# Will this change to a Trainium2 kernel pass its check?

The kernel runs 3 model parts in a row (pe, gru, lumina) on the 8 cores of one Trainium2 chip. It is written with Tile and Bass and kept as a source tree under src/, which a build step joins into one file. The check builds it, runs it in the instruction-level simulator with the race detector on, and compares the outputs with a reference. The source before the change passes.

## The change

~~~diff
--- a/src/common/banks.py
+++ b/src/common/banks.py
@@ -38,9 +38,9 @@
     ("mean", (3, 4), "l_qkv", "l_qkv", ()),
     ("l_v", (6, 7), "l_qkv", "l_qkv", ()),
     ("l_score", (0, 1, 2), "l_att", "l_att", ()),
-    ("l_max", (3, 4, 5), "l_att", "l_att", ()),
+    ("l_max", (3, 4, 6), "l_att", "l_att", ()),
     ("l_out", (3, 4, 5), "l_att", "l_att", ("l_max",)),
-    ("l_row", (6, 7), "l_att", "l_att", ()),
+    ("l_row", (7, 2), "l_att", "l_att", ("l_score",)),
     ("warm_att", (7,), "l_att", "l_att", ("l_row",)),
     ("early", (7,), "l_att", "l_att", ("l_row", "warm_att")),
     ("part", (0, 1, 2, 6), "l_wo", "l_wo", ()),
--- a/src/lumina/attention.py
+++ b/src/lumina/attention.py
@@ -2,7 +2,7 @@
 from src.common.names import ACT, AXIS, P
 from src.lumina.config import HEADS, SCALE, TILES, TOKENS
 BANKS_MAX, BANKS_ROW, BANKS_SCORE, BANKS_OUT = (banks.of(n) for n in ("l_max", "l_row", "l_score", "l_out"))
-def run(k, turns, v, beside, idle):
+def run(k, turns, v, beside, idle, spare):
     nc, sb = k.nc, k.sb
     maxima, rows, probs, done = {}, {}, {}, {}
     turns[2].hold(k.pe)
@@ -17,6 +17,7 @@
     for h in range(HEADS):
         copier = (k.act, k.act, k.dve)[h]
         rows[h] = copier, softmax.max_rows(k, sb.l_m2[:, 2 * h : 2 * h + 2], maxima[h], TILES, ring, sb.l_qa[64:65, h], copier)
+    spare()
     for h in range(HEADS):
         ps = sb.bank(BANKS_SCORE[h])
         k.pe.after(*rows[h])
--- a/src/lumina/layer.py
+++ b/src/lumina/layer.py
@@ -19,8 +19,8 @@
         self.turn = enter.spread_angles(k, self.batch)
     def make(self):
         self.mark = self.turn()
-def weigh_heads(k, turns, v, early):
-    mixed = attention.run(k, turns, v, early.seed, early.make)
+def weigh_heads(k, turns, v, early, spare):
+    mixed = attention.run(k, turns, v, early.seed, early.make, spare)
     early.keep()
     output.partials(k, mixed)
 def middle(k, x, idle, fill):
--- a/src/lumina/plan.py
+++ b/src/lumina/plan.py
@@ -70,7 +70,7 @@
 AFTER_TRUNK = ("l_recv", "l_h2all", "l_rsall", "l_u", "l_bgu", "l_PT", "l_lnr", "l_rl", "l_m2", "l_send", "l_x2", "l_x2b", "l_c", "l_sq2", "l_rstd", "l_h2", "l_hid", "l_sg", "l_y", "l_yn", "g_yT")
 def trunk_use(rows):
     return [row[0] for row in rows if row[0] not in AFTER_TRUNK]
-HEADS_USE = ("k_mats", "k_minus", "pe_y0", "g_hT", "g_w_o", "g_b_o", "g_yT", "l_qa", "l_ka", "l_va", "l_m2", "l_PT", "l_lnr", "l_rl", "l_mix", "l_w_o", "l_send", "l_recv")
+HEADS_USE = ("k_mats", "k_minus", "v_cols", "pe_x2", "pe_y0", "g_hT", "g_w_o", "g_b_o", "g_yT", "l_qa", "l_ka", "l_va", "l_m2", "l_PT", "l_lnr", "l_rl", "l_mix", "l_w_o", "l_send", "l_recv")
 MIDDLE_USE = ("k_mats", "k_eps", "v_cols", "w_dn_last", "pe_hid", "pe_x2", "pe_y0", "pe_y0n", "g_yT", "g_y1", "l_mod", "l_g2", "l_recv", "l_x2", "l_xT", "l_x2b", "l_c", "l_sq2", "l_rstd", "l_h2", "l_h2all", "l_rsall", "l_w_gate", "l_w_up", "l_sh2", "l_bgu")
 TAIL_USE = (
     "k_mats", "l_mod", "l_recv", "l_x2", "l_h2all", "l_rsall", "l_u", "l_bgu", "l_w_gate", "l_w_up", "l_w_down", "l_sg", "l_hid", "l_send", "l_y", "l_yn",
--- a/src/schedule.py
+++ b/src/schedule.py
@@ -41,10 +41,9 @@
         wide_rows, narrow_rows = (0, sb.pe_y0n[:, 0, 0:768], (k.act, wide)), (8, sb.pe_y0n[0:32, 1, 0:768], (k.act, narrow))
         k.x.to_first([y0.pieces(k, wide_rows, narrow_rows), y1.pieces(k, (4, sb.g_y1[0:32, 1], (k.act, last)))])
         turns, v = project.run(k, folded, angles.mark, ones, seventh.some)
-        mlp.output_chunk(k, y, 7, seventh.ps, seventh.mark)
     early = gru.Early(k, g)
     with passage(k, "heads", plan.HEADS_USE):
-        lumina.weigh_heads(k, turns, v, early)
+        lumina.weigh_heads(k, turns, v, early, lambda: mlp.output_chunk(k, y, 7, seventh.ps, seventh.mark))
     shifted = []
     def send_early():
         free = (k.act, k.act.n), (k.dve, k.dve.n)
~~~

## Review

The diff moves banks of l_max and l_row in src/common/banks.py and lets l_row share banks with l_score. Which banks does each row of that table hold, and what do the phase columns and the tuple of names mean?

~~~text
$ cat -n src/common/banks.py | sed -n '1,80p'
1	from src.common.stages import STAGES
2	ROWS = (
3	    ("tile", (0, 1), "start", "qkv", ()),
4	    ("q", (2,), "start", "qkv", ()),
5	    ("k", (3,), "start", "qkv", ()),
6	    ("pair", (4, 5), "start", "qkv", ()),
7	    ("v", (6,), "start", "qkv", ()),
8	    ("spare", (7,), "start", "qkv", ()),
9	    ("max", (0, 1, 2), "att", "att", ()),
10	    ("max_first", (1, 2, 3, 4), "att", "att", ("max",)),
11	    ("score", (3, 4, 5), "att", "att", ("max_first",)),
12	    ("out", (6, 7), "att", "att", ()),
13	    ("mod", (5,), "att", "att", ("score",)),
14	    ("own", (1, 2), "att", "att", ("max", "max_first")),
15	    ("wo0", (0,), "att", "att", ("max",)),
16	    ("norm0", (1, 2), "att", "att", ("max", "max_first", "own")),
17	    ("wo1", (0,), "wo", "wo", ()),
18	    ("norm1", (1, 2), "wo", "wo", ()),
19	    ("up0", (3, 4, 0, 1), "wo", "up", ("wo1", "norm1")),
20	    ("wo2", (5,), "wo", "wo", ()),
21	    ("norm2", (6, 7), "wo", "wo", ()),
22	    ("up", (2, 5, 6, 7), "up", "up", ()),
23	    ("down", (0, 1, 2, 3), "down", "down", ()),
24	    ("rows0", (4, 7), "gru_out", "gru_out", ()),
25	    ("gate_rx", (0, 1), "gru", "gru", ()),
26	    ("gate_z", (2, 3), "gru", "gru", ()),
27	    ("gate_h", (4,), "gru", "gru", ()),
28	    ("state", (5, 6), "down", "gru", ()),
29	    ("warm_gru", (7,), "gru", "gru", ()),
30	    ("shift", (7, 3), "gru", "gru", ("gate_z", "warm_gru")),
31	    ("angles", (1,), "gru", "gru", ("gate_rx",)),
32	    ("late", (1, 3), "gru", "gru_out", ("gate_rx", "gate_z", "shift", "angles")),
33	    ("norm_x", (0, 2), "gru_out", "l_in", ()),
34	    ("rows1_late", (5,), "gru_out", "l_in", ()),
35	    ("down_last", (5,), "l_in", "l_qkv", ("rows1_late",)),
36	    ("warm_in", (3,), "l_in", "l_in", ()),
37	    ("pack", (0, 1, 2), "l_qkv", "l_qkv", ()),
38	    ("mean", (3, 4), "l_qkv", "l_qkv", ()),
39	    ("l_v", (6, 7), "l_qkv", "l_qkv", ()),
40	    ("l_score", (0, 1, 2), "l_att", "l_att", ()),
41	    ("l_max", (3, 4, 5), "l_att", "l_att", ()),
42	    ("l_out", (3, 4, 5), "l_att", "l_att", ("l_max",)),
43	    ("l_row", (6, 7), "l_att", "l_att", ()),
44	    ("warm_att", (7,), "l_att", "l_att", ("l_row",)),
45	    ("early", (7,), "l_att", "l_att", ("l_row", "warm_att")),
46	    ("part", (0, 1, 2, 6), "l_wo", "l_wo", ()),
47	    ("sum", (7, 0), "l_wo", "l_wo", ("part",)),
48	    ("rows1_early", (2,), "l_wo", "l_wo", ("part",)),
49	    ("l_norm", (3, 4), "l_wo", "l_wo", ()),
50	    ("warm_wo2", (5,), "l_wo", "l_wo", ()),
51	    ("down_late", (5,), "l_wo", "l_wo", ("warm_wo2",)),
52	    ("shift2", (6,), "l_wo", "l_wo", ("part",)),
53	    ("rows0_late", (6,), "l_wo", "l_wo", ("part", "shift2")),
54	    ("gate", (0, 2), "l_ff", "l_ff", ()),
55	    ("gated", (1, 6), "l_ff", "l_ff", ()),
56	    ("part2", (3, 4, 5, 7), "l_down", "l_down", ()),
57	    ("sum2", (0, 6), "l_down", "l_down", ()),
58	    ("rows2", (1, 2, 3, 4), "l_down", "l_down", ("part2",)),
59	)
60	def checked(rows):
61	    stage, table = STAGES.index, {}
62	    for i, (name, banks, first, last, _) in enumerate(rows):
63	        for other, others, a, b, _ in rows[:i]:
64	            meet = stage(first) <= stage(b) and stage(a) <= stage(last) and set(banks) & set(others)
65	            assert not meet or other in rows[i][4], (other, name)
66	        table[name] = banks
67	    return table
68	TABLE = checked(ROWS)
69	def of(name):
70	    banks = TABLE[name]
71	    return banks[0] if len(banks) == 1 else banks
~~~

Each row gives name, banks, first and last stage, and permitted sharers. down_last (line 35) holds bank 5 until l_qkv, l_max leaves bank 5 for 6, l_out keeps 5, and l_row now meets l_score in bank 2. In src/lumina/attention.py, named by the diff, in what order are l_max, l_row, l_score and l_out taken, written and waited for around the new spare call?

~~~text
$ cat -n src/lumina/attention.py | sed -n '1,60p'
1	from src.common import banks, softmax
2	from src.common.names import ACT, AXIS, P
3	from src.lumina.config import HEADS, SCALE, TILES, TOKENS
4	BANKS_MAX, BANKS_ROW, BANKS_SCORE, BANKS_OUT = (banks.of(n) for n in ("l_max", "l_row", "l_score", "l_out"))
5	def run(k, turns, v, beside, idle):
6	    nc, sb = k.nc, k.sb
7	    maxima, rows, probs, done = {}, {}, {}, {}
8	    turns[2].hold(k.pe)
9	    k.pe.after(k.act, v)
10	    for h in range(HEADS):
11	        ps = sb.bank(BANKS_MAX[h])
12	        for t in range(TILES):
13	            inst = nc.tensor.matmul(ps[:, t * TOKENS : (t + 1) * TOKENS], lhsT=sb.l_qa[:, h, t * P : (t + 1) * P], rhs=sb.l_ka[:, h], start=True, stop=True)
14	        k.dve.after(k.pe, k.pe.mark(inst))
15	        maxima[h] = k.dve.mark(nc.vector.reduce_max(out=sb.l_m2[:, 2 * h : 2 * h + 2], in_=ps.rearrange("p (t n) -> p t n", t=TILES), axis=AXIS.X))
16	    ring = softmax.Pass(BANKS_ROW)
17	    for h in range(HEADS):
18	        copier = (k.act, k.act, k.dve)[h]
19	        rows[h] = copier, softmax.max_rows(k, sb.l_m2[:, 2 * h : 2 * h + 2], maxima[h], TILES, ring, sb.l_qa[64:65, h], copier)
20	    for h in range(HEADS):
21	        ps = sb.bank(BANKS_SCORE[h])
22	        k.pe.after(*rows[h])
23	        for t in range(TILES):
24	            inst = nc.tensor.matmul(ps[:, t * TOKENS : (t + 1) * TOKENS], lhsT=sb.l_ka[:, h, t * P : (t + 1) * P], rhs=sb.l_qa[:, h], start=True, stop=True)
25	        k.act.after(k.pe, k.pe.mark(inst))
26	        probs[h] = k.act.mark(nc.scalar.activation(out=sb.l_PT[:, h].rearrange("p t n -> p (t n)"), in_=ps, func=ACT.Exp, scale=SCALE))
27	    for h in range(HEADS):
28	        k.pe.after(k.dve, maxima[h])
29	        beside(h)
30	        for t in range(TILES):
31	            done[h] = softmax.value_unit(k, sb.bank(BANKS_OUT[h])[:, 0:TOKENS], sb.l_va[:, t, h], sb.l_PT[:, h, t], probs[h], t == 0, t == TILES - 1)
32	    idle()
33	    mixed = {}
34	    for group in ((0, 1), (2,)):
35	        slot = group[0] // 2
36	        for h in group:
37	            mine, sums = softmax.halves(h == 1)
38	            k.act.after(k.pe, done[h])
39	            inst = softmax.log(k, sb.l_lnr[mine, slot], sb.bank(BANKS_OUT[h])[sums, 0:TOKENS])
40	        k.act.chain(inst)
41	        rows = slice(0, 64 * len(group))
42	        k.dve.after(k.act, k.act.mark(softmax.inverse(k, sb.l_rl[rows, slot], sb.l_lnr[rows, slot])))
43	        for h in group:
44	            mine = softmax.halves(h == 1)[0]
45	            k.dve.after(k.pe, done[h])
46	            mixed[h] = k.dve.mark(nc.vector.tensor_mul(sb.l_mix[mine, h // 2], sb.bank(BANKS_OUT[h])[mine, 0:TOKENS], sb.l_rl[mine, slot]))
47	    return mixed
~~~

The table in src/common/banks.py shows the permitted sharers but not the moment of the chunk 7 accesses. The diff defers mlp.output_chunk out of src/schedule.py into attention. What stands in src/schedule.py before and after that call, and where is the object seventh made?

~~~text
$ cat -n src/schedule.py | sed -n '1,75p'
1	from concourse import mybir
2	from src.common import banks, tables
3	from src.common.results import Rows
4	from src.common.sections import passage
5	from src.common.warm import warm
6	from src.gru import layer as gru
7	from src.gru.output import rows as rows_of
8	from src.lumina import enter, fold, plan, project
9	from src.lumina import layer as lumina
10	from src.lumina import mlp as mlp_of_lumina
11	from src.pe import layer as pe
12	from src.pe import mlp
13	def run(k):
14	    with k.tc.manual_schedule(engines={mybir.EngineType.SP}):
15	        stages(k)
16	def stages(k):
17	    sb = k.sb
18	    y0, y0_last, y1 = Rows(k, "y0", 10, 768), Rows(k, "y0_last", 10, 256), Rows(k, "y1", 6, 768)
19	    y2 = [Rows(k, "y2a", 2, 768), Rows(k, "y2b", 2, 768)]
20	    with passage(k, "trunk", plan.trunk_use(sb.rows), (), (y0, y1)):
21	        y, entry, angles = pe.run(k)
22	        angles.spread(k)
23	        ones, folded, y0_rows = enter.blank(k), fold.Fold(k), mlp.RowsOf(k, y, banks.of("rows0"))
24	        weights = lumina.Late(k)
25	        g, late = gru.run(k, entry, weights.beside, folded, angles.make)
26	        x, free = enter.norm_and_send(k, g, late, lambda: y0_rows.turn(range(3)))
27	        weights.behind()
28	        folded.scale()
29	        folded.weights()
30	        last = rows_of(k, sb.l_xT[:, 0:6], (k.dve, x), banks.of("rows1_late"), sb.g_y1[:, 1], k.act)
31	        y0_rows.turn(range(3, 6))
32	        wide, narrow = y0_rows.copy(slice(0, 768))
33	        for line, mark in free:
34	            k.pe.after(line, mark)
35	        project.seed(k, folded, (0,))
36	        seventh = mlp.LateChunk(k, 7, banks.of("down_last"), [(k.act, last)])
37	        k.pe.after(k.act, narrow)
38	        project.seed(k, folded, (1,))
39	        enter.blank_rows(k)
40	        k.x.arrived(k.pool, "nall")
41	        wide_rows, narrow_rows = (0, sb.pe_y0n[:, 0, 0:768], (k.act, wide)), (8, sb.pe_y0n[0:32, 1, 0:768], (k.act, narrow))
42	        k.x.to_first([y0.pieces(k, wide_rows, narrow_rows), y1.pieces(k, (4, sb.g_y1[0:32, 1], (k.act, last)))])
43	        turns, v = project.run(k, folded, angles.mark, ones, seventh.some)
44	        mlp.output_chunk(k, y, 7, seventh.ps, seventh.mark)
45	    early = gru.Early(k, g)
46	    with passage(k, "heads", plan.HEADS_USE):
47	        lumina.weigh_heads(k, turns, v, early)
48	    shifted = []
49	    def send_early():
50	        free = (k.act, k.act.n), (k.dve, k.dve.n)
51	        mark = early.rows()
52	        shifted.append(mlp_of_lumina.shift_columns(k, free))
53	        k.x.arrived(k.pool, "att1")
54	        k.x.to_first([y1.pieces(k, (0, sb.g_y1[0:64, 0], mark))])
55	    with passage(k, "middle", plan.MIDDLE_USE, (y0, y1), (y0_last,)):
56	        sixth = mlp.LateChunk(k, 6, banks.of("down_late"))
57	        x2 = lumina.middle(k, x, send_early, sixth.some)
58	        mlp.output_chunk(k, y, 6, sixth.ps, sixth.mark)
59	        wide, narrow = mlp.late_rows(k, y, banks.of("rows0_late"))
60	        warm(k, banks.of("warm_wo2"), 5)
61	        k.x.arrived(k.pool, "h2b")
62	        y0_last.spread(k, (0, sb.pe_y0n[:, 0, 768:1024], (k.act, wide)), (8, sb.pe_y0n[0:32, 1, 768:1024], (k.act, narrow)))
63	        for out in (y0, y1):
64	            out.arrived(k, k.sp)
65	        k.x.arrived(k.sp, "h2b")
66	        tables.use(k, tables.SILU)
67	    y0.store(k, k.outs[0], slice(0, 768), (k.nc.sync,) * 2)
68	    y1.store(k, k.outs[1])
69	    with passage(k, "wide", (), (y0_last,)):
70	        y0_last.arrived(k, k.sp)
71	    y0_last.store(k, k.outs[0], slice(768, 1024))
72	    with passage(k, "tail", plan.TAIL_USE, y2[:1], y2[1:]):
73	        mlp_of_lumina.run(k, x2, shifted[0], lambda part, rows, *ready: k.x.to_first([y2[part].pieces(k, (0, rows, *ready))]))
74	        k.x.departed(k.pool, k.x.so_far())
75	        y2[0].arrived(k, k.sp)
~~~

Attention lines 10 to 31: l_max[2] moves to bank 6, l_row to 7 and 2, l_score[2] is bank 2, and l_out[2] stays in bank 5, after the k.pe waits on k.dve for rows[2] at line 22 and for maxima at line 28. Schedule line 36 builds chunk 7 and line 44 outputs it. Which engine reads seventh.ps in output_chunk of src/pe/mlp.py, what does it write, and what does it wait for?

~~~text
$ cat -n src/pe/mlp.py | sed -n '1,80p'
1	from src.common import banks, vectors
2	from src.common.names import ACT, ALU, P
3	from src.pe.config import FIRST, HIDDEN, KC, OWN
4	from src.pe.plan import DN_COLS
5	HC = HIDDEN // P
6	BANKS, BANKS_FIRST, BANKS_DOWN = banks.of("up"), banks.of("up0"), banks.of("down")
7	NOW = DN_COLS // P
8	def gelu(k, j, cols, ps):
9	    return k.nc.scalar.activation(out=k.sb.pe_hid[:, j, cols], in_=ps, func=ACT.Gelu_apprx_tanh, bias=vectors.col(k, "pe_b_up", j), scale=1.0)
10	def product(k, j, c, out, rhs, start):
11	    if j % 4 == 0 and c == 0:
12	        k.stream.wait(k.pe, f"w_up{j // 4}")
13	    w = k.sb.w_up[:, j // 4, c, (j % 4) * P : (j % 4 + 1) * P]
14	    return k.nc.tensor.matmul(out, lhsT=w, rhs=rhs[:, c], start=start, stop=(c == KC - 1), skip_group_check=True)
15	def first_outs(k, part):
16	    ps, each = k.sb.bank(BANKS_FIRST[part]), HC // 4
17	    return [(each * part + i, ps[:, i * FIRST : (i + 1) * FIRST]) for i in range(each)]
18	def first_part(k, part, ready):
19	    for pair in ready:
20	        k.pe.after(*pair)
21	    for i, (j, out) in enumerate(first_outs(k, part)):
22	        for c in range(KC):
23	            inst = product(k, j, c, out, k.sb.pe_h2a, i + c == 0)
24	    return k.pe.mark(inst)
25	def up(k, ready, parts):
26	    nc, sb = k.nc, k.sb
27	    act, early = {}, [(part, *out) for part in range(4) for out in first_outs(k, part)]
28	    def take_early():
29	        part, j, out = early.pop(0)
30	        k.act.after(k.pe, parts[part])
31	        gelu(k, j, slice(0, FIRST), out)
32	    for _ in range(HC // 4):
33	        take_early()
34	    k.pe.after(*ready)
35	    for j in range(HC):
36	        ps = sb.bank(BANKS[j % 4])[:, 0 : OWN - FIRST]
37	        k.pe.after(k.act, act.get(j - 4))
38	        for c in range(KC):
39	            inst = product(k, j, c, ps, sb.pe_h2, c == 0)
40	        k.act.after(k.pe, k.pe.mark(inst))
41	        act[j] = k.act.mark(gelu(k, j, slice(FIRST, OWN), ps))
42	        if early:
43	            take_early()
44	        if j % 4 == 3:
45	            k.up_done[j // 4] = k.pe.n
46	    return act
47	def move_residual(k, mark, cols):
48	    k.pool.after(k.dve, mark)
49	    bias = k.sb.v_bdls[:, :].unsqueeze(2).broadcast_to([P, KC, cols.stop - cols.start])
50	    k.x2_moved = k.pool.mark(k.nc.gpsimd.tensor_add(k.sb.pe_x2[:, :, cols], k.sb.pe_x2e[:, :, cols], bias))
51	def output_chunk(k, y, m, ps, mark):
52	    k.dve.after(k.pe, mark)
53	    y[m] = k.dve.mark(
54	        k.nc.vector.scalar_tensor_tensor(
55	            out=k.sb.pe_y0[:, m], in0=ps, scalar=vectors.col(k, "pe_ls_m", m), in1=k.sb.pe_x2[:, m], op0=ALU.mult, op1=ALU.add
56	        )
57	    )
58	def down(k, act, follow):
59	    nc, sb = k.nc, k.sb
60	    y = {}
61	    k.dve.after(k.pool, k.x2_moved)
62	    for m in range(NOW):
63	        ps = sb.bank(BANKS_DOWN[m % 4])[:, 0:OWN]
64	        k.pe.after(k.act, act[HC // 2])
65	        k.pe.after(k.dve, y.get(m - 4))
66	        for j in range(HC):
67	            if m == 0:
68	                k.pe.after(k.act, act[j])
69	                if j % 4 == 0:
70	                    k.stream.wait(k.pe, f"w_dn{j // 4}")
71	            inst = nc.tensor.matmul(ps, lhsT=sb.w_dn[:, j, m * P : (m + 1) * P], rhs=sb.pe_hid[:, j], start=(j == 0), stop=(j == HC - 1))
72	        output_chunk(k, y, m, ps, k.pe.mark(inst))
73	        follow(m, y[m])
74	    k.down_done = k.pe.n
75	    return y
76	class LateChunk:
77	    def __init__(self, k, m, bank, free=()):
78	        self.k, self.free, self.next = k, free, 0
79	        self.ps, self.cols = k.sb.bank(bank)[:, 0:OWN], slice((m - NOW) * P, (m - NOW + 1) * P)
80	    def some(self, count=HC):
~~~

Schedule line 43 passes seventh.some to project.run and takes turns and v from it; attention lines 8 and 9 hold turns[2] on k.pe and wait for v on k.act. Which banks does src/lumina/project.py use, which marks are turns[2] and v, and do they cover the reads of banks 6, 7 and 2?

~~~text
$ cat -n src/lumina/project.py | sed -n '1,80p'
1	from src.common import banks, consts, norm, rope, vectors
2	from src.common.names import ACT, ALU, P
3	from src.lumina.config import EPS, TOKENS, XC
4	BANKS, BANKS_MEAN, BANKS_V = banks.of("pack"), banks.of("mean"), banks.of("l_v")
5	def packs(k):
6	    sb, low, high = k.sb, slice(0, 64), slice(64, 128)
7	    return (
8	        ("lumina_gq", [(low, sb.l_qa[0:64, 0], k.act), (high, sb.l_qa[0:64, 1], k.act)]),
9	        ("lumina_gqk", [(low, sb.l_qa[0:64, 2], k.act), (high, sb.l_ka[0:64, 0], k.act)]),
10	        ("lumina_gk", [(low, sb.l_ka[0:64, 1], k.act), (high, sb.l_ka[0:64, 2], k.dve)]),
11	    )
12	def seed(k, fold, tiles):
13	    for i in range(3) if 0 in tiles else ():
14	        fold.seed(k.sb.bank(BANKS[i])[:, 0:TOKENS], i * P, P, True)
15	    for t in tiles:
16	        fold.seed(k.sb.bank(BANKS_V[t])[:, 0:192], 384, 192, False)
17	def product(k, i, fold):
18	    nc, sb = k.nc, k.sb
19	    ps = sb.bank(BANKS[i])[:, 0:TOKENS]
20	    for c in range(XC):
21	        k.pe.after(k.dve, fold.folded[0, c])
22	        inst = nc.tensor.matmul(ps, lhsT=sb.l_w_qkv[:, c, i * P : (i + 1) * P], rhs=sb.l_nall[:, :, c], start=False, stop=(c == XC - 1), skip_group_check=True)
23	    raw = k.pe.mark(inst)
24	    k.act.after(k.pe, raw)
25	    return raw, k.act.mark(nc.scalar.activation(out=sb.l_sq[:, i], in_=ps, func=ACT.Square))
26	def head_norm(k, i, raw, square, gain):
27	    nc, sb = k.nc, k.sb
28	    ms = sb.bank(BANKS_MEAN[i % 2])[:, 0:TOKENS]
29	    k.pe.after(k.act, square)
30	    mean = k.pe.mark(nc.tensor.matmul(ms, lhsT=sb.k_head[:, :], rhs=sb.l_sq[:, i], start=True, stop=True))
31	    m = norm.root(k, BANKS_MEAN[i % 2], TOKENS, mean, 1, consts.eps(k, EPS), sb.l_ln[:, i], sb.l_rs[:, i])
32	    k.dve.after(k.pe, raw)
33	    k.dve.after(k.act, m)
34	    return k.dve.mark(nc.vector.scalar_tensor_tensor(out=sb.l_qg[:, i], in0=sb.bank(BANKS[i])[:, 0:TOKENS], scalar=vectors.col(k, gain), in1=sb.l_rs[:, i], op0=ALU.mult, op1=ALU.mult))
35	def values(k, fold, t):
36	    nc, sb = k.nc, k.sb
37	    ps = sb.bank(BANKS_V[t])[:, 0:192]
38	    for c in range(XC):
39	        k.pe.after(k.dve, fold.folded[1, c])
40	        for i in range(4):
41	            rows = ps[32 * i : 32 * i + 32]
42	            inst = nc.tensor.matmul(rows, lhsT=sb.l_nall[:, 4 * t + i, c], rhs=sb.l_w_qkv[:, c, 384:576], start=False, stop=(c == XC - 1), skip_group_check=True)
43	    return k.pe.mark(inst)
44	def keep_values(k, t, mark):
45	    nc, sb = k.nc, k.sb
46	    ps = sb.bank(BANKS_V[t])[:, 0:192]
47	    k.act.after(k.pe, mark)
48	    for head in range(3):
49	        at = 64 * (head % 2)
50	        inst = nc.scalar.copy(sb.l_va[:, t, head, at : at + 64], ps[:, 64 * head : 64 * head + 64])
51	    return k.act.mark(inst)
52	def turn(k, i, mark):
53	    return rope.add(k, mark, BANKS[i], TOKENS, k.sb.l_t1[:, i], k.sb.l_t2[:, i], packs(k)[i][1])
54	def angled(k, i, normed):
55	    sb = k.sb
56	    return rope.products(k, sb.l_qg[:, i], (k.dve, normed), sb.l_cosT[:, :], sb.l_sinT[:, :], sb.l_t1[:, i], sb.l_t2[:, i], None)
57	def run(k, fold, tables, ones, fill):
58	    gains = [gain for gain, _ in packs(k)]
59	    k.dve.after(k.act, tables)
60	    k.act.after(k.pool, ones)
61	    k.x.arrived(k.pe, "nall")
62	    raws, squares, marks, turns = {}, {}, {}, {}
63	    for i in range(2):
64	        raws[i], squares[i] = product(k, i, fold)
65	    marks[0] = angled(k, 0, head_norm(k, 0, raws[0], squares[0], gains[0]))
66	    raws[2], squares[2] = product(k, 2, fold)
67	    marks[1] = angled(k, 1, head_norm(k, 1, raws[1], squares[1], gains[1]))
68	    v0 = values(k, fold, 0)
69	    marks[2] = angled(k, 2, head_norm(k, 2, raws[2], squares[2], gains[2]))
70	    v1 = values(k, fold, 1)
71	    turns[0] = turn(k, 0, marks[0])
72	    fill(8)
73	    turns[1] = turn(k, 1, marks[1])
74	    keep_values(k, 0, v0)
75	    fill(10)
76	    turns[2] = turn(k, 2, marks[2])
77	    fill(14)
78	    return turns, keep_values(k, 1, v1)
~~~

Attention line 16 gives BANKS_ROW to softmax.Pass and line 19 calls softmax.max_rows with a ring. How does src/common/softmax.py pick a bank for each head, what does it wait for before reusing one, and on which engines does it read the banks?

~~~text
$ cat -n src/common/softmax.py | sed -n '1,80p'
1	from src.common.names import ACT, AXIS, P
2	class Pass:
3	    def __init__(self, banks):
4	        self.banks, self.count, self.written, self.read = banks, 0, {}, {}
5	    def take(self, k):
6	        u = self.count
7	        self.count += 1
8	        if u >= len(self.banks):
9	            k.pe.after(*self.read[u - len(self.banks)])
10	        return u, self.banks[u % len(self.banks)]
11	def max_unit(k, ring, q, keys, k0, n, out):
12	    nc = k.nc
13	    u, bank = ring.take(k)
14	    ps = k.sb.bank(bank, -(-n // 512))
15	    for at in range(0, n, 512):
16	        m = min(512, n - at)
17	        inst = nc.tensor.matmul(ps[:, at : at + m], lhsT=q, rhs=keys[:, k0 + at : k0 + at + m], start=True, stop=True)
18	    ring.written[u] = k.pe.mark(inst)
19	    k.dve.after(k.pe, ring.written[u])
20	    ring.read[u] = (k.dve, k.dve.mark(nc.vector.reduce_max(out=out, in_=ps[:, 0:n], axis=AXIS.X)))
21	def max_rows(k, m, mark, count, ring, q_row, copier):
22	    nc = k.nc
23	    u, bank = ring.take(k)
24	    ps = k.sb.bank(bank)[:, 0 : count * P]
25	    k.pe.after(k.dve, mark)
26	    for i in range(count):
27	        lhs = m[:, i : i + 1].broadcast_to([P, P])
28	        inst = nc.tensor.matmul(ps[:, i * P : (i + 1) * P], lhsT=lhs, rhs=k.sb.k_minus[:, :], start=True, stop=True)
29	    ring.written[u] = k.pe.mark(inst)
30	    copier.after(k.pe, ring.written[u])
31	    copy = nc.scalar.copy if copier is k.act else nc.vector.tensor_copy
32	    ring.read[u] = (copier, copier.mark(copy(q_row, ps[64:65])))
33	    return ring.read[u][1]
34	def score_unit(k, ring, q, keys, n, scale, probs, probs_free):
35	    nc = k.nc
36	    u, bank = ring.take(k)
37	    ps = k.sb.bank(bank)[:, 0 : len(keys) * n].rearrange("p (t n) -> p t n", n=n)
38	    for t, tile in enumerate(keys):
39	        inst = nc.tensor.matmul(ps[:, t], lhsT=tile, rhs=q, start=True, stop=True)
40	    ring.written[u] = k.pe.mark(inst)
41	    k.act.after(k.pe, ring.written[u])
42	    k.act.after(*probs_free)
43	    ring.read[u] = (k.act, k.act.mark(nc.scalar.activation(out=probs, in_=ps, func=ACT.Exp, scale=scale)))
44	    return ring.read[u][1]
45	def value_unit(k, out, values, probs, probs_mark, first, last):
46	    k.pe.after(k.act, probs_mark)
47	    return k.pe.mark(k.nc.tensor.matmul(out, lhsT=values, rhs=probs, start=first, stop=last))
48	def weigh_unit(k, out, values, probs, mark, first, last):
49	    k.pe.after(k.act, mark)
50	    for t in range(out.shape[1]):
51	        inst = k.nc.tensor.matmul(out[:, t], lhsT=probs[:, t * P : (t + 1) * P], rhs=values, start=first and t == 0, stop=last, skip_group_check=True)
52	    return inst
53	def halves(odd):
54	    return (slice(64, 128), slice(0, 64)) if odd else (slice(0, 64), slice(64, 128))
55	def log(k, out, sums):
56	    return k.nc.scalar.activation(out=out, in_=sums, func=ACT.Ln)
57	def inverse(k, out, logs):
58	    return k.nc.scalar.activation(out=out, in_=logs, func=ACT.Exp, scale=-1.0)
~~~

Project lines 73 to 78 read banks 6 and 7 on k.act before the mark v, and Pass.take (softmax lines 5 to 10, called at line 23) alternates l_row banks with a wait for the copier. Chunk 7's bank 5 is read on k.dve by src/pe/mlp.py line 54, now after rows[2], while l_out[2] overwrites it. Where are Early, seed, make, hold, after, bank and passage defined, to see what orders that?

~~~text
$ grep -rnE 'class Early|def (seed|keep|make|hold|after|bank|passage|weigh_heads|warm|partials|halves|rows|mark|chain|col|late_rows)\b|down_last|seventh' src
src/pe/norm.py:16:def rows(k, s, t):
src/pe/layer.py:31:    down, down_last = load.down_weights(k)
src/pe/layer.py:59:    k.stream.each(down_last, 2, 8, [(k.pe, k.mod)])
src/pe/mlp.py:107:def late_rows(k, y, bank):
src/pe/attention.py:91:def keep(k, s, j):
src/gru/output.py:8:    def seed(self, parts=(0, 1)):
src/gru/output.py:36:def rows(k, x, mark, bank, out, line):
src/gru/layer.py:26:    def seed():
src/gru/layer.py:36:class Early:
src/gru/layer.py:39:    def seed(self, i):
src/gru/layer.py:41:    def make(self):
src/gru/layer.py:43:    def keep(self):
src/gru/layer.py:47:    def rows(self):
src/gru/state.py:45:def keep(k, g, s):
src/gru/load.py:2:def halves(out, in_):
src/schedule.py:36:        seventh = mlp.LateChunk(k, 7, banks.of("down_last"), [(k.act, last)])
src/schedule.py:43:        turns, v = project.run(k, folded, angles.mark, ones, seventh.some)
src/schedule.py:44:        mlp.output_chunk(k, y, 7, seventh.ps, seventh.mark)
src/common/warm.py:1:def warm(k, bank, count):
src/common/arena.py:31:    def bank(self, first, count=1):
src/common/sections.py:3:def passage(k, name, uses, rows=(), sends=()):
src/common/banks.py:35:    ("down_last", (5,), "l_in", "l_qkv", ("rows1_late",)),
src/common/lines.py:7:    def mark(self, inst):
src/common/lines.py:11:    def chain(self, inst):
src/common/lines.py:15:    def after(self, line, value):
src/common/rope.py:32:    def hold(self, line):
src/common/vectors.py:28:def col(k, name, i=0, count=1):
src/common/softmax.py:53:def halves(odd):
src/lumina/output.py:7:def partials(k, mixed):
src/lumina/layer.py:20:    def make(self):
src/lumina/layer.py:22:def weigh_heads(k, turns, v, early):
src/lumina/project.py:12:def seed(k, fold, tiles):
src/lumina/mod.py:29:def keep(k, mark):
src/lumina/fold.py:46:    def seed(self, out, at, n, turned):
src/lumina/load.py:1:def rows(k, name):
~~~

The grep places class Early in src/gru/layer.py lines 36 to 47 and its parts in src/gru/output.py. Attention calls early.seed as beside(h) before the k.pe writes to bank 5 for h = 2. Do seed and make bring any k.pe wait on k.dve that is later than the read of seventh.ps?

~~~text
$ cat -n src/gru/layer.py | sed -n '1,56p'
1	from src.common import banks, tables
2	from src.common.lines import Batch
3	from src.common.warm import warm
4	from src.gru import load, output, state, steps
5	def prefetch(k, between):
6	    up, first = k.up_done, load.input_weights(k)
7	    between = [(key, [(out, in_)]) for key, out, in_ in between]
8	    for items, mark in ((first[:3], k.wo_done), (first[3:], up[0]), (load.recurrent_weights(k), up[3]), (between, up[7]), (load.output_weights(k), up[7])):
9	        for key, parts in items:
10	            k.stream.pieces(key, parts, [(k.pe, mark), (k.pool, k.x2_moved), (k.dve, k.x2_read)])
11	def small_loads(k, free):
12	    batch = Batch(k.tc, "gru_small")
13	    for line, mark in free:
14	        k.pool.after(line, mark)
15	    load.small(k, batch)
16	    return batch
17	class Entry:
18	    def __init__(self, k, small):
19	        self.k, self.g, self.small, self.blank = k, steps.Steps(), small, state.blank(k)
20	    def chunk(self, c, mark):
21	        if c == 0:
22	            state.first(self.k, self.g, self.small, self.blank)
23	        self.last = mark
24	def run(k, entry, start, fold, angles):
25	    g, late = entry.g, output.Output(k, 2, 1, banks.of("late"))
26	    def seed():
27	        k.pe.after(k.act, fold.rows)
28	        warm(k, banks.of("warm_gru"), 2)
29	        late.seed()
30	    def beside(parts):
31	        return lambda: [part() for part in parts]
32	    fills = {3: (fold.scale, fold.scale), 4: (fold.scale, fold.scale), 5: (fold.scale, fold.keep_shift)}
33	    steps.run(k, g, entry.last, {0: start, 4: beside((angles, fold.shift)), 5: seed}, fills)
34	    tables.use(k, tables.ATTENTION)
35	    return g, late
36	class Early:
37	    def __init__(self, k, g):
38	        self.k, self.g, self.part = k, g, output.Output(k, 0, 2, (banks.of("early"),))
39	    def seed(self, i):
40	        self.part.seed((i,))
41	    def make(self):
42	        self.made = self.part.add(self.g, 0)
43	    def keep(self):
44	        k = self.k
45	        k.act.after(k.pe, self.made)
46	        self.kept = k.act.mark(k.nc.scalar.copy(k.sb.g_yT[:, :, :], self.part.banks[0]))
47	    def rows(self):
48	        k = self.k
49	        return k.act, output.rows(k, k.sb.g_yT[:, :, :], (k.act, self.kept), banks.of("rows1_early"), k.sb.g_y1[:, 0], k.act)
~~~

The grep places output parts of the gru at src/gru/output.py line 8, from which Early takes its seed. Which waits does k.pe meet there, and on whose mark, before l_out[2] starts in bank 5?

~~~text
$ cat -n src/gru/output.py | sed -n '1,50p'
1	from src.common.names import P
2	from src.gru.config import FIRST_BLOCK, KC, SEQ
3	PAIR = 2 * SEQ
4	class Output:
5	    def __init__(self, k, first, pairs, banks):
6	        self.k, self.first, self.pairs, self.n, self.each = k, first, pairs, PAIR * pairs, KC // len(banks)
7	        self.banks = [k.sb.bank(bank)[:, 0 : self.each * self.n].rearrange("p (m t) -> p m t", t=self.n) for bank in banks]
8	    def seed(self, parts=(0, 1)):
9	        k, sb, x0 = self.k, self.k.sb, SEQ * FIRST_BLOCK + PAIR * self.first
10	        chunk = [self.banks[m // self.each][:, m % self.each] for m in range(KC)]
11	        for m in range(KC) if 0 in parts else ():
12	            rhs = sb.pe_y0[:, m, x0 : x0 + self.n]
13	            k.nc.tensor.matmul(chunk[m], lhsT=sb.k_ident[:, :], rhs=rhs, start=m % self.each == 0, stop=False, skip_group_check=True)
14	        for m in range(KC) if 1 in parts else ():
15	            lhs = sb.g_b_o[:, m * P : (m + 1) * P]
16	            k.nc.tensor.matmul(chunk[m], lhsT=lhs, rhs=sb.k_ones[0:1, 0 : self.n], start=False, stop=False, skip_group_check=True)
17	        for i in range(8):
18	            k.stream.wait(k.pe, f"g_w_o{i}")
19	    def add(self, g, i):
20	        k, sb = self.k, self.k.sb
21	        last = 2 * (self.first + self.pairs)
22	        for chunks, line, marks in ((range(4), k.act, g.heads), (range(4, KC), k.dve, g.tails)):
23	            k.pe.after(line, marks[last])
24	            for m in range(self.each):
25	                at = (self.each * i + m) * P
26	                for c in chunks:
27	                    lhs = sb.g_w_o[:, c, at : at + P]
28	                    inst = self.product(i, m, lhs, c)
29	        return k.pe.mark(inst)
30	    def product(self, i, m, lhs, c):
31	        at = 64 * self.first + 48
32	        rhs = self.k.sb.g_hT[:, c].rearrange("p s b -> p (s b)")[:, at : at + 64 * self.pairs - 32]
33	        if self.pairs == 2:
34	            rhs = self.k.sb.g_hT[:, c, 1:5].rearrange("p (i s) b -> p i (s b)", i=2)[:, :, 16:48]
35	        return self.k.nc.tensor.matmul(self.banks[i][:, m], lhsT=lhs, rhs=rhs, start=False, stop=c == KC - 1, skip_group_check=True)
36	def rows(k, x, mark, bank, out, line):
37	    n = x.shape[2]
38	    ps = k.sb.bank_bf(bank)[0:n, 0 : KC * P]
39	    k.pe.after(*mark)
40	    for m in range(KC):
41	        inst = k.nc.tensor.transpose(ps[:, m * P : (m + 1) * P], x[:, m], k.sb.k_ident[:, :])
42	    line.after(k.pe, k.pe.mark(inst))
43	    return line.mark((k.nc.scalar.copy if line is k.act else k.nc.vector.tensor_copy)(out[0:n], ps))
~~~

The grep places after, mark and chain in src/common/lines.py lines 7 to 15. Are these the semaphore waits and increments of each engine, so that an ordering in bank 5 exists if k.pe.after names k.dve with a value at or above the chunk 7 mark?

~~~text
$ cat -n src/common/lines.py | sed -n '1,30p'
1	class Line:
2	    def __init__(self, tc, engine, name):
3	        self.e, self.name = engine, name
4	        self.sem = tc.alloc_semaphore(f"line_{name}")
5	        self.n = 0
6	        self.seen = {}
7	    def mark(self, inst):
8	        inst.then_inc(self.sem, 1)
9	        self.n += 1
10	        return self.n
11	    def chain(self, inst):
12	        value = self.mark(inst)
13	        self.after(self, value)
14	        return value
15	    def after(self, line, value):
16	        if value and self.seen.get(line.name, 0) < value:
17	            self.e.wait_ge(line.sem, value)
18	            self.seen[line.name] = value
19	class Batch:
20	    def __init__(self, tc, name):
21	        self.name, self.sem, self.n = name, tc.alloc_semaphore(f"batch_{name}"), 0
22	    def load(self, engine, out, in_):
23	        engine.dma_start(out=out, in_=in_).then_inc(self.sem, 16)
24	        self.n += 16
25	        return self
26	    def done(self, line):
27	        if line.seen.get(self.name, 0) < self.n:
28	            line.e.wait_ge(self.sem, self.n)
29	            line.seen[self.name] = self.n
~~~

The grep places passage in src/common/sections.py line 3 and HEADS_USE gains v_cols and pe_x2 in the diff. How does a passage turn its use list into dependencies, and does it put a barrier at its ends or between engines inside it?

~~~text
$ cat -n src/common/sections.py | sed -n '1,40p'
1	from contextlib import contextmanager
2	@contextmanager
3	def passage(k, name, uses, rows=(), sends=()):
4	    lines = (k.pe, k.act, k.dve, k.pool) if uses else ()
5	    done = {(r.got, 1): [r.buf[:, :, :]] for r in rows}
6	    if uses:
7	        fin = k.tc.alloc_semaphore(f"fin_{name}")
8	        done[fin, len(lines)] = [*k.sb.whole(uses), *(r.buf[:, :, :] for r in sends)]
9	    with k.tc.tile_critical(name=name, done=done):
10	        yield
11	        for line in lines:
12	            line.after(line, line.n)
13	            line.e.nop().then_inc(fin, 1)
~~~

Passage waits each line at its end and adds nothing between engines inside. Seed lines 11 to 13 read pe_y0[:, m] on k.pe for m below KC without a k.dve wait. How large is KC, is chunk 7 read, and which lines name pe_y0?

~~~text
$ grep -rnE '^KC\b.*=|^SEQ\b.*=|^(FIRST_BLOCK|OWN|DIM|D|NOW|FIRST)\b.*=|y\[7\]|"pe_y0"|sb\.pe_y0\[' src
src/pe/config.py:3:KC = WIDTH // P
src/pe/config.py:5:OWN = TOKENS // CORES
src/pe/config.py:9:FIRST = 64
src/pe/mlp.py:7:NOW = DN_COLS // P
src/pe/mlp.py:55:            out=k.sb.pe_y0[:, m], in0=ps, scalar=vectors.col(k, "pe_ls_m", m), in1=k.sb.pe_x2[:, m], op0=ALU.mult, op1=ALU.add
src/pe/mlp.py:99:            k.nc.tensor.transpose(self.a[:, m * P : (m + 1) * P], sb.pe_y0[:, m, 0:P], sb.k_ident[:, :])
src/pe/mlp.py:100:            inst = k.nc.tensor.transpose(self.b[:, m * P : (m + 1) * P], sb.pe_y0[:, m, P:OWN], sb.k_ident[:, :])
src/pe/mlp.py:113:        nc.tensor.transpose(a[:, at], sb.pe_y0[:, m, 0:P], sb.k_ident[:, :])
src/pe/mlp.py:114:        inst = nc.tensor.transpose(b[:, at], sb.pe_y0[:, m, P:OWN], sb.k_ident[:, :])
src/pe/plan.py:50:    ("pe_y0", A0 + 19200, (P, 8, 160), BF, "down", "l_wo"),
src/gru/config.py:3:KC = 6
src/gru/config.py:4:FIRST_BLOCK = 4
src/gru/output.py:12:            rhs = sb.pe_y0[:, m, x0 : x0 + self.n]
src/gru/steps.py:21:    calls = [lambda c=c: by_gate(k, sb.pe_y0[:, c, x0 : x0 + 2 * SEQ], sb.g_w_in[:, c], gates, out, c == 0, False) for c in range(KC)]
src/common/arena.py:3:FIRST, END = 16512, 229344
src/lumina/config.py:3:KC, XC = WIDTH // P, 6
src/lumina/config.py:6:OWN = 32
src/lumina/plan.py:73:HEADS_USE = ("k_mats", "k_minus", "pe_y0", "g_hT", "g_w_o", "g_b_o", "g_yT", "l_qa", "l_ka", "l_va", "l_m2", "l_PT", "l_lnr", "l_rl", "l_mix", "l_w_o", "l_send", "l_recv")
src/lumina/plan.py:74:MIDDLE_USE = ("k_mats", "k_eps", "v_cols", "w_dn_last", "pe_hid", "pe_x2", "pe_y0", "pe_y0n", "g_yT", "g_y1", "l_mod", "l_g2", "l_recv", "l_x2", "l_xT", "l_x2b", "l_c", "l_sq2", "l_rstd", "l_h2", "l_h2all", "l_rsall", "l_w_gate", "l_w_up", "l_sh2", "l_bgu")
~~~

src/gru/config.py line 3 gives KC = 6, so seed reads pe_y0 chunks 0 to 5 and not chunk 7, which closes that hazard. Between the k.dve read of seventh.ps and the k.pe write of l_out[2], the lines read give no order. Does the check report a data race in bank 5?

## Verdict

1. The change defers the k.dve read of chunk 7 (down_last, bank 5) from schedule.py line 44 to after max_rows, moves l_max[2] to bank 6, and moves l_row to banks 7 and 2. 2. Banks 6 and 7: keep_values reads them on k.act, and attention.py line 9 waits for v. The ring waits for the copier before reusing bank 7. Closed. 3. Bank 2: l_score[2] follows the waits on all rows at line 22, closed. The rope reader of bank 2 is likely covered by turns[2].hold, whose body was not read; open but light. 4. pe_y0: Early.seed on k.pe reads chunks 0 to 5 (gru KC = 6), output_chunk writes chunk 7. Closed. v_cols and pe_x2 enter HEADS_USE and are in MIDDLE_USE already. 5. Bank 5, the heaviest: before, output_chunk preceded the reduce_max operations on k.dve, so the k.pe wait for maxima or rows[2] also covered its read. Now the read follows rows[2] on k.dve. k.pe waits for rows[2] (line 22), for maxima (line 28, already seen) and for probs on k.act (softmax.py line 46). k.act waits for k.pe in the score loop, not for the chunk 7 mark. Early.seed waits for stream pieces. So value_unit for h = 2 writes bank 5 with start=True while nothing orders it after the k.dve read of seventh.ps. 6. The race detector likely reports a data race.

Forecast: data race.

## The check

~~~text
tile_stack_pe_gru_lumina.py: 47 modules, 2384 lines
E   concourse.bass_interp.WorkerRaceCondition: Worker process crashed during simulation: 1 (exit code 1), 2 (exit code 1), 3 (exit code 1), 4 (exit code 1), 5 (exit code 1), 6 (exit code 1), 7 (exit code 1), 8 (exit code 1)
E   Worker 1 raised bass_rust.PsumBankConflict: PSUM bank conflict (core 0): PE WRITE(psum_banks) and the earlier DVE READ(psum_banks) both use PSUM bank 5, partitions 0-31, and nothing orders them: the earlier instruction is DVE instruction #247 and engine PE is only synchronized with DVE instructions through #246. Two engines may not access one 2048-byte PSUM bank within the same 32-partition quadrant at the same time, reads included and whether or not their bytes overlap (here partitions 0-127 on DVE and 0-127 on PE): the bank is one single-ported RAM per partition and the hardware does not arbitrate. On trn2 the NEFF runs to completion and NRT reports TRAINIUM_NC_ERROR_TYPE_PSUM_COLLISION (NRT_EXEC_COMPLETED_WITH_ERR, code 1004), a colliding read can return corrupted data and a colliding Activation or DVE write is mostly dropped; measured for every pairing of a PE write, an Activation read or write and a DVE read or write in one block, clean across quadrants and across banks. Order the two with a semaphore wait, or put them on different banks. (neuron-cc's scheduler fences such p
E   Prior Instruction I-5158 : DVE TensorScalarPtr out=[dt.bfloat16@timed_kernel/pe_y0_153_set+1120:[[1280, 128], [1, 160]]] in=[dt.float32@psum_banks_set+2560:[[4096, 128], [1, 160]], dt.float32@timed_kernel/v_cols_100_set+47:[[128, 128], [1, 1]], dt.float32@timed_kernel/pe_x2_140_set+1120:[[1280, 128], [1, 160]]] op0=AluOpType.mult reverse0=False op1=AluOpType.add reverse1=False apply_transpose=False is_tensor_scalar_addr=False is_scalar_tensor_tensor=True is_tensor_tensor_scan=False negate_second_output=False  update:S[line_dve]++1 layer=timed_kernel
E   Current Instruction I-5192 :  PE Matmult wait:S[line_act]>=197 out=[dt.float32@psum_banks_set+2560:[[4096, 128], [1, 256]]] in=[dt.bfloat16@timed_kernel/l_PT_216_set+1024:[[1536, 128], [1, 256]], dt.bfloat16@timed_kernel/l_va_215_set+256:[[768, 128], [1, 128]]] start_tensor_calc=True stop_tensor_calc=False tile_size=(128, 128) tile_position=(0, 0)  update:S[line_pe]++1 layer=timed_kernel
E   Prior READ AP: PhysicalAccessPattern(ap=[[4096, 128], [1, 160]], offset=2560, dtype=dt.float32, dynamic_ap_info=None, memref='psum_banks', memsetref='psum_banks_set', shape_register=None, bass_ap=None)
E   Current WRITE AP: PhysicalAccessPattern(ap=[[4096, 128], [1, 256]], offset=2560, dtype=dt.float32, dynamic_ap_info=None, memref='psum_banks', memsetref='psum_banks_set', shape_register=None, bass_ap=None)
E   Prior Instruction Traceback:
E     File "test_sim_stack_pe_gru_lumina.py", line 1161, in test_tile_stack_pe_gru_lumina
E       _rtest()
E     File "test_sim_stack_pe_gru_lumina.py", line 867, in test_tile_stack_pe_gru_lumina
E       _ret = tile_stack_pe_gru_lumina_kernel(tc, ins, outs)
E     File "src/main.py:35, in tile_stack_pe_gru_lumina_kernel
E       schedule__run(k)
E     File "src/schedule.py:15, in schedule__run
E       schedule__stages(k)
E     File "src/schedule.py:46, in schedule__stages
E       lumina_layer__weigh_heads(k, turns, v, early, lambda: pe_mlp__output_chunk(k, y, 7, seventh.ps, seventh.mark))
E     File "src/lumina/layer.py:23, in lumina_layer__weigh_heads
E       mixed = lumina_attention__run(k, turns, v, early.seed, early.make, spare)
E     File "src/lumina/attention.py:20, in lumina_attention__run
E       spare()
E     File "src/schedule.py:46, in <lambda>
E       lumina_layer__weigh_heads(k, turns, v, early, lambda: pe_mlp__output_chunk(k, y, 7, seventh.ps, seventh.mark))
E     File "src/pe/mlp.py:54, in pe_mlp__output_chunk
E       k.nc.vector.scalar_tensor_tensor(
E   Current Instruction Traceback:
E     File "test_sim_stack_pe_gru_lumina.py", line 1161, in test_tile_stack_pe_gru_lumina
E       _rtest()
E     File "test_sim_stack_pe_gru_lumina.py", line 867, in test_tile_stack_pe_gru_lumina
E       _ret = tile_stack_pe_gru_lumina_kernel(tc, ins, outs)
E     File "src/main.py:35, in tile_stack_pe_gru_lumina_kernel
E       schedule__run(k)
E     File "src/schedule.py:15, in schedule__run
E       schedule__stages(k)
E     File "src/schedule.py:46, in schedule__stages
E       lumina_layer__weigh_heads(k, turns, v, early, lambda: pe_mlp__output_chunk(k, y, 7, seventh.ps, seventh.mark))
E     File "src/lumina/layer.py:23, in lumina_layer__weigh_heads
E       mixed = lumina_attention__run(k, turns, v, early.seed, early.make, spare)
E     File "src/lumina/attention.py:32, in lumina_attention__run
E       done[h] = common_softmax__value_unit(k, sb.bank(lumina_attention__BANKS_OUT[h])[:, 0:lumina_config__TOKENS], sb.l_va[:, t, h], sb.l_PT[:, h, t], probs[h], t == 0, t == lumina_config__TILES - 1)
E     File "src/common/softmax.py:47, in common_softmax__value_unit
E       return k.pe.mark(k.nc.tensor.matmul(out, lhsT=values, rhs=probs, start=first, stop=last))
E   (The other workers' errors are in this exception's `raised`, and on stderr.)
1 failed
~~~

## Finding the cause

The output reports a PSUM bank conflict in bank 5, not a data race: an earlier k.dve read of chunk 7 and a k.pe write of l_out[2] at attention.py line 32, k.pe being synchronized through k.dve instruction 246 while the read is 247. Does a k.pe wait for the k.dve mark of the deferred chunk, placed before head 2 in the value loop, remove the conflict?

The message names PSUM bank 5: the k.dve scalar_tensor_tensor of output_chunk (src/pe/mlp.py line 54) reads the chunk 7 sums, and the k.pe matmul of l_out[2] (src/common/softmax.py line 47, called from src/lumina/attention.py line 32) writes the bank. The change calls spare() after the loop of max_rows, so the read follows the copy of rows[2] on k.dve. The wait for maxima[h] before the value units and the wait for rows[2] before the scores both end before it, and the matmul waits for k.act. Before the change the read stood ahead of the maxima on k.dve, so these waits covered it. The inserted spare() call set the conflict off.

~~~diff
--- a/src/lumina/attention.py
+++ b/src/lumina/attention.py
@@ -18,6 +18,7 @@
         copier = (k.act, k.act, k.dve)[h]
         rows[h] = copier, softmax.max_rows(k, sb.l_m2[:, 2 * h : 2 * h + 2], maxima[h], TILES, ring, sb.l_qa[64:65, h], copier)
     spare()
+    spared = k.dve.n
     for h in range(HEADS):
         ps = sb.bank(BANKS_SCORE[h])
         k.pe.after(*rows[h])
@@ -28,6 +29,8 @@
     for h in range(HEADS):
         k.pe.after(k.dve, maxima[h])
         beside(h)
+        if h == HEADS - 1:
+            k.pe.after(k.dve, spared)
         for t in range(TILES):
             done[h] = softmax.value_unit(k, sb.bank(BANKS_OUT[h])[:, 0:TOKENS], sb.l_va[:, t, h], sb.l_PT[:, h, t], probs[h], t == 0, t == TILES - 1)
     idle()
~~~

The k.pe queue now waits for the chunk 7 mark of k.dve before the first matmul of l_out[2], which orders the write of bank 5 after the read. The k.pe marks that the k.dve waits ahead of that instruction name all come before the new wait, so no cycle arises. The check likely passes.

~~~text
tile_stack_pe_gru_lumina.py: 47 modules, 2387 lines
Relative error of output 0 in the simulator: 2.944e-03
Relative error of output 1 in the simulator: 4.072e-03
Relative error of output 2 in the simulator: 4.547e-03
1 passed
~~~

The fix was run again with one part left out at a time (lines of the changed kernel):
- src/lumina/attention.py:21: needed; without it: E   NameError: name 'spared' is not defined
- src/lumina/attention.py:31: needed; without it: E   concourse.bass_interp.WorkerRaceCondition: Worker process crashed during simulation: 1 (exit code 1), 2 (exit code 1), 3 (exit code 1), 4 (exit code 1), 5 (exit code 1), 6 (exit code 1), 7 (exit c

## Why

The change defers output_chunk for chunk 7 to the spare() call in src/lumina/attention.py, after the max_rows loop. Its k.dve read of PSUM bank 5 (down_last) then follows the copy of rows[2], while k.pe waits on k.dve no further than that copy before value_unit writes l_out[2] in bank 5. The run of the changed kernel reported this pair: DVE instruction 247, with PE synchronized through 246. With a k.pe wait for the k.dve count taken after spare(), placed before the value units of head 2, the check passed.

Bank 5 held in the run where the k.pe wait on k.dve ahead of the l_out[2] write reached the chunk 7 read, and failed in the run where it ended one instruction short.

Read before the verdict: src/common/banks.py:1-80, src/lumina/attention.py:1-60, src/schedule.py:1-75, src/pe/mlp.py:1-80, src/lumina/project.py:1-80, src/common/softmax.py:1-80, src/gru/layer.py:1-56, src/gru/output.py:1-50, src/common/lines.py:1-30, src/common/sections.py:1-40.
